# Will this change to a Trainium2 kernel pass its check?

The kernel runs 3 model parts in a row (glmedge, zamba, falcon3) on the 8 cores of one Trainium2 chip. It is written with Tile and Bass and kept as a source tree under src/, which a build step joins into one file. The check builds it, runs it in the instruction-level simulator with the race detector on, and compares the outputs with a reference. The source before the change passes.

## The change

~~~diff
--- a/src/common/arena.py
+++ b/src/common/arena.py
@@ -21,8 +21,11 @@
         return self.tensors[name]
 class Bank:
     def __init__(self, k, name, handle):
-        self.k, self.name = k, name
+        self.k, self.name, self.handle = k, name, handle
         self.f32, self.bf = handle[:], handle[:].bitcast(BF)
+    def resume(self):
+        self.k.now.used.setdefault(self.name, self.handle[:])
+        return self
     def free(self, *marks):
         self.k.last(self.name, *marks)
         self.k.held.discard(self.name)
--- a/src/common/ctx.py
+++ b/src/common/ctx.py
@@ -8,7 +8,7 @@
         engines = (nc.tensor, nc.scalar, nc.vector, nc.gpsimd)
         self.lanes = [Lane(tc, eng, name) for eng, name in zip(engines, ("pe", "act", "dve", "pool"))]
         self.pe, self.act, self.dve, self.pool = self.lanes
-        self.sp, self.now, self.held, self.qkv = nc.sync, None, set(), {}
+        self.sp, self.now, self.held, self.qkv, self.acc = nc.sync, None, set(), {}, None
         self.arena = Arena(nc, stack)
         self.stream = Stream(self)
         self.mm = Ring(self, self.arena.banks[0:4])
--- a/src/common/lanes.py
+++ b/src/common/lanes.py
@@ -31,7 +31,10 @@
             span = self.spans.setdefault(name, {})
             span.update((i, lane.count) for i, lane in enumerate(self.k.lanes) if lane.count > before[i])
     def ends_of(self, name):
-        return self.ends.get(name) or [(self.k.lanes[i], count) for i, count in self.spans[name].items()]
+        if name in self.ends:
+            return self.ends[name]
+        span = self.spans.get(name) or {i: lane.count for i, lane in enumerate(self.k.lanes) if lane.count}
+        return [(self.k.lanes[i], count) for i, count in span.items()]
 @contextmanager
 def section(k, name):
     for lane in k.lanes:
--- /dev/null
+++ b/src/common/warm.py
@@ -0,0 +1,7 @@
+def warm(k, n):
+    bank, taps = k.mm.hold(k.pe), k.t("cbias")
+    wide = taps[:].unsqueeze(1).broadcast_to([128, 4, 128])
+    for _ in range(n):
+        mm = k.pe.matmul(bank.f32.rearrange("p (a b) -> p a b", a=4), lhsT=k.t("ident")[:], rhs=wide, start=True, stop=True)
+    bank.free(k.pe.tick(mm))
+
--- a/src/glmedge/ffn.py
+++ b/src/glmedge/ffn.py
@@ -4,17 +4,18 @@
 def stats(k, b):
     r = k.t(f"r2{b}")[:, 0:1]
     k.now.post(f"r2{b}", norms.gathered(k, r, k.t(f"x1g{b}")[:, :, 256:258], c.D, c.EPS))
-def half(k, b, n):
-    t, now, r = k.t, k.now, k.t(f"r2{b}")[:, 0:1]
-    sil, part = t(f"sil{n}"), t(f"hid{b % 2}")[:, 384 * n : 384 * n + 384]
-    gate, full = product(k, b, f"wg{n}")
+def gate(k, b, n):
+    now, bank, full = k.now, *product(k, b, f"wg{n}")
     k.act.wait(full, *now.get(f"r2{b}"), *now.get(f"sil{n} read"))
-    ready = k.act.tick(k.act.activation(sil[:], gate.f32[:, 0:384], ACTF.Silu, scale=r))
-    gate.free(ready)
-    up, full = product(k, b, f"wu{n}")
-    k.dve.wait(full, ready, *now.get(f"hid{b % 2}{n} read"))
-    ready = k.dve.tick(k.dve.scalar_tensor_tensor(part, up.f32[:, 0:384], r, sil[:], ALU.mult, ALU.mult))
-    up.free(ready)
+    ready = k.act.tick(k.act.activation(k.t(f"sil{n}")[:], bank.f32[:, 0:384], ACTF.Silu, scale=k.t(f"r2{b}")[:, 0:1]))
+    bank.free(ready)
+    now.post(f"sil{n}", ready)
+def up(k, b, n):
+    now, bank, full = k.now, *product(k, b, f"wu{n}")
+    part = k.t(f"hid{b % 2}")[:, 384 * n : 384 * n + 384]
+    k.dve.wait(full, *now.get(f"sil{n}"), *now.get(f"r2{b}"), *now.get(f"hid{b % 2}{n} read"))
+    ready = k.dve.tick(k.dve.scalar_tensor_tensor(part, bank.f32[:, 0:384], k.t(f"r2{b}")[:, 0:1], k.t(f"sil{n}")[:], ALU.mult, ALU.mult))
+    bank.free(ready)
     now.post(f"sil{n} read", ready)
     now.post(f"hid{b % 2}{n}", ready)
     k.last(f"x1g{b}", full, *now.get(f"r2{b}"))
--- a/src/glmedge/qkv.py
+++ b/src/glmedge/qkv.py
@@ -9,10 +9,9 @@
         mm = k.pe.matmul(k.qkv[b].f32, lhsT=hT[:, 8 * h + ch, :], rhs=w[:, ch, :], start=h == ch == 0, stop=h == 1 and ch == 7)
     full = k.pe.tick(mm)
     k.last(f"wqkv{h}", full)
-    if h:
-        split(k, b, k.qkv[b], full)
-def split(k, b, bank, full):
-    t = k.t
+    k.now.post(f"qkv{b}", full)
+def split(k, b):
+    t, bank, full = k.t, k.qkv[b], k.now.get(f"qkv{b}")[0]
     r = t(f"r1{b}")[:, 0:1]
     heads, qkb = bank.f32[:, 0:384].rearrange("p (h e) -> p h e", h=3), t(f"qkb{b % 2}")
     k.act.wait(full, *k.now.get(f"r1{b}"), *k.now.get("rot0 read"))
--- a/src/schedule.py
+++ b/src/schedule.py
@@ -50,69 +50,74 @@
             do(enter.stats, b)
             do(qkv.products, b, 0)
         do(qkv.products, 0, 1)
+        do(qkv.split, 0)
         do(qkv.products, 1, 1)
         do(qkv.columns, 0)
         do(attend.scores, 0)
+        do(qkv.split, 1)
         do(attend.weigh, 0)
         do(qkv.products, 2, 1)
+        do(attend.turn, 0)
         do(qkv.columns, 1)
-        do(attend.turn, 0)
+        do(attend.mix, 0)
         do(attend.scores, 1)
-        do(attend.mix, 0)
+        do(qkv.split, 2)
         do(attend.weigh, 1)
         do(qkv.columns, 2)
+        do(attend.turn, 1)
         do(attend.scores, 2)
-        do(attend.turn, 1)
+        do(attend.mix, 1)
         do(attend.weigh, 2)
-        do(attend.mix, 1)
         do(attend.turn, 2)
         do(attend.mix, 2)
     for b in BLOCKS:
         x.gather(t(f"mixg{b}")[:].rearrange("p r h t -> p r (h t)"), t(f"mixs{b}")[:].rearrange("p h t -> p (h t)"))
     for b in BLOCKS:
         with section(k, f"project{b}") as do:
-            if b == 0:
-                do(project.product, 0)
-            if b < 2:
-                do(project.product, b + 1)
+            do(project.product, b)
             do(project.pack, b)
         x.gather(t(f"x1g{b}")[:], t(f"pay{b}")[:])
     issue("loads3", [k.stream.hold("x1g0"), *load.ffn(k, 1), *load.down(k), *load2.constants(k), *load2.first(k), *load2.gate(k)])
     issue("loads4", [*load3.keys(k, 0), *load3.keys(k, 1)])
     with section(k, "ffn01") as do:
         do(ffn.stats, 0)
-        do(ffn.half, 0, 0)
+        do(ffn.gate, 0, 0)
+        do(ffn.up, 0, 0)
         do(ffn.stats, 1)
-        do(ffn.half, 1, 0)
+        do(ffn.gate, 1, 0)
+        do(ffn.up, 1, 0)
         do(ffn.turn, 0, 0)
-        do(ffn.half, 0, 1)
+        do(ffn.gate, 0, 1)
+        do(ffn.up, 0, 1)
         do(ffn.turn, 1, 0)
-        do(ffn.half, 1, 1)
+        do(ffn.gate, 1, 1)
         do(ffn.turn, 0, 1)
+        do(ffn.up, 1, 1)
         do(down.product, 0)
         do(ffn.turn, 1, 1)
         do(ffn.stats, 2)
-        do(ffn.half, 2, 0)
+        do(ffn.gate, 2, 0)
+        do(ffn.up, 2, 0)
         do(down.product, 1)
         do(ffn.turn, 2, 0)
     for b in (0, 1):
         x.scatter(t(f"recv{b}")[:, :, 0:256], t(f"part{b % 2}")[:, :, 0:256])
     with section(k, "ffn2") as do:
         do(down.leave, 0)
-        do(ffn.half, 2, 1)
+        do(ffn.gate, 2, 1)
         do(down.pack, 0)
+        do(ffn.up, 2, 1)
+    x.gather(t("x1g0")[:], t("pay0")[:])
+    with section(k, "down2") as do:
         do(ffn.turn, 2, 1)
         do(down.product, 2)
         do(down.leave, 1)
         do(down.pack, 1)
-    x.gather(t("x1g0")[:], t("pay0")[:])
     x.scatter(t("recv2")[:, :, 0:256], t("part0")[:, :, 0:256])
     x.gather(t("x1g1")[:], t("pay1")[:])
-    for b in (0, 1):
-        x.rows(0, b, t(f"res2{b}")[:])
     setup.start(k)
     setup3.constants(k)
-    issue("loads5", [*load2.out(k), *load3.constants(k), *load3.products(k), *load3.out(k)])
+    issue("loads5", [k.stream.hold("x1g1"), *load2.out(k), *load3.constants(k), *load3.products(k), *load3.out(k)])
 def layer2(k):
     t, x, issue = k.t, k.exchange, k.stream.issue
     with section(k, "first") as do:
@@ -159,27 +164,29 @@
         do(scan.links, 1, 0)
         do(taps.weigh, 2)
         do(gate.leave, 0)
+        do(inproj.gate, 2)
         do(hand.hand)
     x.gather(t("h3g")[:], t("pay3")[:])
-    x.rows(1, 0, t("res30")[:])
+    for b in (0, 1):
+        x.rows(0, b, t(f"res2{b}")[:])
     with section(k, "products3") as do:
-        do(inproj.gate, 2)
         do(steps.sums, 2)
         do(taps.shift, 2)
-        do(keys.keys, 0)
+        do(scan.mix, 1, 0)
+        do(scan.fades, 1, 1)
+        do(scan.links, 1, 1)
         do(qkv3.products)
     x.gather(t("q3g")[:], t("q3s")[:])
+    x.rows(1, 0, t("res30")[:])
     issue("loads6", [*load3.keys(k, 2), *load3.values(k)])
     setup3.zeros(k)
     with section(k, "ssm1") as do:
-        do(scan.mix, 1, 0)
-        do(scan.fades, 1, 1)
-        do(scan.links, 1, 1)
+        do(scan.mix, 1, 1)
+        do(gate.combine, 1)
         do(taps.columns, 2)
         do(steps.rows, 2)
+        do(keys.keys, 0)
         do(keys.keys, 1)
-        do(scan.mix, 1, 1)
-        do(gate.combine, 1)
         do(scan.fades, 2, 0)
         do(scan.links, 2, 0)
         do(gate.turn, 1)
--- a/src/zamba/gate.py
+++ b/src/zamba/gate.py
@@ -4,8 +4,8 @@
 def combine(k, b):
     t, now, m = k.t, k.now, k.t("m")[:]
     k.dve.wait(*now.get("acc"), *now.get("vskip"), *now.get("m read"))
-    summed = k.dve.tick(k.dve.tensor_tensor(m, now.acc.f32, t("vskip")[:], ALU.add))
-    now.acc.free(summed)
+    summed = k.dve.tick(k.dve.tensor_tensor(m, k.acc.resume().f32, t("vskip")[:], ALU.add))
+    k.acc.free(summed)
     now.post("vskip read", summed)
     k.dve.wait(summed, *now.get(f"sz{b % 2}"))
     gated = k.dve.tick(k.dve.tensor_tensor(m, m, t(f"sz{b % 2}")[:], ALU.mult))
--- a/src/zamba/scan.py
+++ b/src/zamba/scan.py
@@ -36,11 +36,10 @@
 def mix(k, b, r):
     t, now, i = k.t, k.now, ring(b, r)
     mask = t(f"mask{i}")
-    if r == 0:
-        now.acc = k.mm.hold(k.pe)
+    k.acc = k.mm.hold(k.pe) if r == 0 else k.acc.resume()
     k.pe.wait(*now.get(f"mask{i}"), *now.get(f"vdt{r}"))
     for h in range(8):
-        out = now.acc.f32[:, h * 64 : (h + 1) * 64]
+        out = k.acc.f32[:, h * 64 : (h + 1) * 64]
         mm = k.pe.matmul(out, lhsT=mask[:, h, :], rhs=t("vdt")[:, r, h, :], start=r == h == 0, stop=r == b and h == 7)
     full = k.pe.tick(mm)
     now.post(f"mask{i} read", full)
~~~

## Review

The diff moves keys.keys for block 0 from section products3 to ssm1, moves rows calls, and adds a hold of x1g1 to loads5 in src/schedule.py. This look reads the schedule around those hunks: in which order do the sections, the exchanges and the issue call loads5 stand before the change?

~~~text
$ cat -n src/schedule.py | sed -n '84,163p'
84	        do(ffn.half, 0, 0)
85	        do(ffn.stats, 1)
86	        do(ffn.half, 1, 0)
87	        do(ffn.turn, 0, 0)
88	        do(ffn.half, 0, 1)
89	        do(ffn.turn, 1, 0)
90	        do(ffn.half, 1, 1)
91	        do(ffn.turn, 0, 1)
92	        do(down.product, 0)
93	        do(ffn.turn, 1, 1)
94	        do(ffn.stats, 2)
95	        do(ffn.half, 2, 0)
96	        do(down.product, 1)
97	        do(ffn.turn, 2, 0)
98	    for b in (0, 1):
99	        x.scatter(t(f"recv{b}")[:, :, 0:256], t(f"part{b % 2}")[:, :, 0:256])
100	    with section(k, "ffn2") as do:
101	        do(down.leave, 0)
102	        do(ffn.half, 2, 1)
103	        do(down.pack, 0)
104	        do(ffn.turn, 2, 1)
105	        do(down.product, 2)
106	        do(down.leave, 1)
107	        do(down.pack, 1)
108	    x.gather(t("x1g0")[:], t("pay0")[:])
109	    x.scatter(t("recv2")[:, :, 0:256], t("part0")[:, :, 0:256])
110	    x.gather(t("x1g1")[:], t("pay1")[:])
111	    for b in (0, 1):
112	        x.rows(0, b, t(f"res2{b}")[:])
113	    setup.start(k)
114	    setup3.constants(k)
115	    issue("loads5", [*load2.out(k), *load3.constants(k), *load3.products(k), *load3.out(k)])
116	def layer2(k):
117	    t, x, issue = k.t, k.exchange, k.stream.issue
118	    with section(k, "first") as do:
119	        do(inproj.stats, 0)
120	        do(inproj.narrow, 0)
121	        do(inproj.values, 0)
122	        do(steps.widths, 0)
123	        do(taps.weigh, 0)
124	        do(inproj.gate, 0)
125	        do(steps.sums, 0)
126	        do(taps.shift, 0)
127	        do(inproj.stats, 1)
128	        do(inproj.narrow, 1)
129	        do(taps.columns, 0)
130	        do(steps.rows, 0)
131	        do(steps.values, 0)
132	        do(down.leave, 2)
133	        do(inproj.values, 1)
134	        do(down.pack, 2)
135	        do(steps.widths, 1)
136	        do(scan.fades, 0, 0)
137	        do(scan.links, 0, 0)
138	        do(taps.weigh, 1)
139	        do(inproj.gate, 1)
140	    x.gather(t("x1g2")[:], t("pay2")[:])
141	    with section(k, "ssm0") as do:
142	        do(scan.mix, 0, 0)
143	        do(gate.combine, 0)
144	        do(steps.sums, 1)
145	        do(taps.shift, 1)
146	        do(inproj.stats, 2)
147	        do(inproj.narrow, 2)
148	        do(gate.turn, 0)
149	        do(taps.columns, 1)
150	        do(steps.rows, 1)
151	        do(steps.values, 1)
152	        do(gate.out, 0)
153	    x.scatter(t("recv0")[:], t("part0")[:])
154	    x.rows(0, 2, t("res22")[:])
155	    with section(k, "hand") as do:
156	        do(inproj.values, 2)
157	        do(steps.widths, 2)
158	        do(scan.fades, 1, 0)
159	        do(scan.links, 1, 0)
160	        do(taps.weigh, 2)
161	        do(gate.leave, 0)
162	        do(hand.hand)
163	    x.gather(t("h3g")[:], t("pay3")[:])
~~~

Before the change issue loads5 follows gather x1g1 in lines 108-115, and sections first, ssm0 and hand follow with rows(0, 2) at line 154. The diff moves keys.keys for block 0 out of products3 to ssm1. This look reads the rest of schedule.py: in which order do products3, the gather of q3g, loads6, zeros, ssm1 and the later sections stand?

~~~text
$ cat -n src/schedule.py | sed -n '163,240p'
163	    x.gather(t("h3g")[:], t("pay3")[:])
164	    x.rows(1, 0, t("res30")[:])
165	    with section(k, "products3") as do:
166	        do(inproj.gate, 2)
167	        do(steps.sums, 2)
168	        do(taps.shift, 2)
169	        do(keys.keys, 0)
170	        do(qkv3.products)
171	    x.gather(t("q3g")[:], t("q3s")[:])
172	    issue("loads6", [*load3.keys(k, 2), *load3.values(k)])
173	    setup3.zeros(k)
174	    with section(k, "ssm1") as do:
175	        do(scan.mix, 1, 0)
176	        do(scan.fades, 1, 1)
177	        do(scan.links, 1, 1)
178	        do(taps.columns, 2)
179	        do(steps.rows, 2)
180	        do(keys.keys, 1)
181	        do(scan.mix, 1, 1)
182	        do(gate.combine, 1)
183	        do(scan.fades, 2, 0)
184	        do(scan.links, 2, 0)
185	        do(gate.turn, 1)
186	        do(steps.values, 2)
187	        do(gate.out, 1)
188	    x.scatter(t("recv1")[:], t("part1")[:])
189	    issue("loads7", load3.keys(k, 3))
190	    for b in BLOCKS:
191	        x.store(0, b)
192	    with section(k, "scan2") as do:
193	        do(scan.mix, 2, 0)
194	        do(scan.fades, 2, 1)
195	        do(scan.links, 2, 1)
196	        do(qkv3.turned)
197	        do(keys.keys, 2)
198	        do(scan.mix, 2, 1)
199	        do(scan.fades, 2, 2)
200	        do(scan.links, 2, 2)
201	        do(qkv3.columns)
202	        do(keys.keys, 3)
203	        do(scan.mix, 2, 2)
204	        do(gate.combine, 2)
205	        do(attend3.scores)
206	        do(gate.turn, 2)
207	        do(attend3.turn)
208	        do(attend3.mix)
209	    x.gather(t("m3g")[:], t("m3s")[:])
210	    with section(k, "out2") as do:
211	        do(gate.out, 2)
212	        do(gate.leave, 1)
213	    x.scatter(t("recv2")[:], t("part0")[:])
214	    x.rows(1, 1, t("res31")[:])
215	    with section(k, "out3") as do:
216	        do(out3.out)
217	    x.gather(t("y3g")[:], t("y3s")[:])
218	    for b in (0, 1):
219	        x.store(1, b)
220	    k.sp.dma_start(out=k.outs[2].rearrange("i (r f) -> i r f", r=8), in_=t("y3g")[:])
221	    with section(k, "end") as do:
222	        do(gate.leave, 2)
223	    x.rows(1, 2, t("res32")[:])
224	    x.store(1, 2)
~~~

Lines 165-174 show issue loads6 with load3.keys(k, 2) after products3 and before ssm1, so the diff puts keys.keys for block 0 behind that issue in program order. Line 34 of src/common/lanes.py, changed in the diff, chooses between ends and spans. How do section and ends_of record when a tile is finished?

~~~text
$ cat -n src/common/lanes.py | sed -n '1,80p'
1	from contextlib import contextmanager
2	class Lane:
3	    def __init__(self, tc, eng, name):
4	        self.eng, self.sem = eng, tc.alloc_semaphore(name)
5	        self.start()
6	    def __getattr__(self, name):
7	        return getattr(self.eng, name)
8	    def start(self):
9	        self.count, self.seen = 0, {}
10	    def tick(self, inst):
11	        inst.then_inc(self.sem, 1)
12	        self.count += 1
13	        return self, self.count
14	    def wait(self, *marks):
15	        for lane, count in filter(None, marks):
16	            if self.seen.get(id(lane), 0) < count:
17	                self.eng.wait_ge(lane.sem, count)
18	                self.seen[id(lane)] = count
19	class Section:
20	    def __init__(self, k):
21	        self.k, self.used, self.ends, self.spans, self.marks = k, {}, {}, {}, {}
22	        self.stage = set()
23	    def post(self, name, *marks):
24	        self.marks[name] = marks
25	    def get(self, name):
26	        return self.marks.get(name, ())
27	    def do(self, stage, *args):
28	        before, self.stage = [lane.count for lane in self.k.lanes], set()
29	        stage(self.k, *args)
30	        for name in self.stage:
31	            span = self.spans.setdefault(name, {})
32	            span.update((i, lane.count) for i, lane in enumerate(self.k.lanes) if lane.count > before[i])
33	    def ends_of(self, name):
34	        return self.ends.get(name) or [(self.k.lanes[i], count) for i, count in self.spans[name].items()]
35	@contextmanager
36	def section(k, name):
37	    for lane in k.lanes:
38	        lane.start()
39	    done, k.now = {}, Section(k)
40	    with k.tc.tile_critical(name=name, done=done):
41	        yield k.now.do
42	        for lane in k.lanes:
43	            if lane.count:
44	                done[lane.sem, lane.count] = []
45	        for tensor, whole in k.now.used.items():
46	            for lane, count in k.now.ends_of(tensor):
47	                done.setdefault((lane.sem, count), []).append(whole)
48	    k.now = None
~~~

Lines 35-48 of lanes.py show that a section is one tile_critical whose done map lists each used tensor under the counts that ends_of returns; by line 21 a new Section starts with empty marks. The diff adds resume to Bank in src/common/arena.py and carries k.acc across sections. How do hold, Ring and Arena choose banks, and where is a bank entered in used?

~~~text
$ cat -n src/common/arena.py | sed -n '1,80p'
1	from concourse import mybir
2	from src.common.types import BF, F32, P
3	KB = 1024
4	BASE, SIZE = 16512, 212_800
5	class Arena:
6	    def __init__(self, nc, stack):
7	        self.nc, self.tensors, self.spans = nc, {}, {}
8	        left = nc._sbuf_addr_for_side("left")
9	        stack.enter_context(nc.sbuf_tensor("arena", [P, BASE - left + SIZE], mybir.dt.uint8))
10	        self.banks = [nc.alloc_psum_tensor(f"bank{i}", [P, 512], F32) for i in range(8)]
11	    def place(self, name, offset, shape, dtype=BF):
12	        size = 4 if dtype == F32 else 2
13	        for n in shape[1:]:
14	            size *= n
15	        assert offset % 32 == 0 and offset + size <= SIZE, (name, offset, size)
16	        assert name not in self.tensors, name
17	        self.spans[name] = (offset, offset + size)
18	        self.tensors[name] = self.nc.alloc_sbuf_tensor_at(name, list(shape), dtype, offset=BASE + offset)
19	        return self.tensors[name]
20	    def __getitem__(self, name):
21	        return self.tensors[name]
22	class Bank:
23	    def __init__(self, k, name, handle):
24	        self.k, self.name = k, name
25	        self.f32, self.bf = handle[:], handle[:].bitcast(BF)
26	    def free(self, *marks):
27	        self.k.last(self.name, *marks)
28	        self.k.held.discard(self.name)
29	class Ring:
30	    def __init__(self, k, banks):
31	        self.k, self.banks, self.turn = k, banks, 0
32	    def hold(self, lane):
33	        handle = self.banks[self.turn % len(self.banks)]
34	        self.turn += 1
35	        name = handle.name
36	        assert name not in self.k.held, f"{name} is still in use"
37	        self.k.held.add(name)
38	        self.k.now.used[name] = handle[:]
39	        lane.wait(*self.k.now.ends.get(name, ()))
40	        return Bank(self.k, name, handle)
~~~

In src/common/ctx.py the diff shows Ring built over arena banks 0 to 3, and held as a set. Where do t, last, held and stream get their meaning, and how does a section enter a tensor in used and stage?

~~~text
$ cat -n src/common/ctx.py | sed -n '1,60p'
1	from src.common.arena import Arena, Ring
2	from src.common.lanes import Lane
3	from src.common.stream import Stream
4	class Ctx:
5	    def __init__(self, tc, ins, outs, stack):
6	        nc = tc.nc
7	        self.tc, self.nc, self.ins, self.outs, self.stack = tc, nc, ins, outs, stack
8	        engines = (nc.tensor, nc.scalar, nc.vector, nc.gpsimd)
9	        self.lanes = [Lane(tc, eng, name) for eng, name in zip(engines, ("pe", "act", "dve", "pool"))]
10	        self.pe, self.act, self.dve, self.pool = self.lanes
11	        self.sp, self.now, self.held, self.qkv = nc.sync, None, set(), {}
12	        self.arena = Arena(nc, stack)
13	        self.stream = Stream(self)
14	        self.mm = Ring(self, self.arena.banks[0:4])
15	        self.tr = Ring(self, self.arena.banks[4:6])
16	        self.sm = Ring(self, self.arena.banks[6:8])
17	    def t(self, name):
18	        if self.now:
19	            self.now.used[name] = self.arena[name][:]
20	            self.now.stage.add(name)
21	        return self.arena[name]
22	    def last(self, name, *marks):
23	        self.now.ends[name] = marks
~~~

Arena lines 29-40 show hold asserting that the next bank is not held, so a carried acc bank can be refused after three further mm holds; ctx lines 17-21 enter tiles in used and stage. The diff also puts keys.keys block 0 behind load3.keys(k, 2). Where are load3.keys, keys.keys, mm.hold and the last calls defined or made in src?

~~~text
$ grep -rnE 'def keys|load3|mm\.hold|product\(k|k\.last\("|def (stream|issue|hold)|kcache|"k[0-9]|kt\{' src
src/schedule.py:8:from src.falcon3 import load as load3
src/schedule.py:81:    issue("loads4", [*load3.keys(k, 0), *load3.keys(k, 1)])
src/schedule.py:115:    issue("loads5", [*load2.out(k), *load3.constants(k), *load3.products(k), *load3.out(k)])
src/schedule.py:172:    issue("loads6", [*load3.keys(k, 2), *load3.values(k)])
src/schedule.py:189:    issue("loads7", load3.keys(k, 3))
src/common/partial.py:2:def product(k, name, xT, weight, chunks, *marks):
src/common/partial.py:5:        bank = k.mm.hold(k.pe)
src/common/partial.py:28:    bank = k.mm.hold(k.pe)
src/common/arena.py:32:    def hold(self, lane):
src/common/stream.py:6:    def issue(self, name, loads, lane=None):
src/common/stream.py:25:    def hold(self, tensor):
src/zamba/inproj.py:7:def product(k, b, name, n):
src/zamba/inproj.py:8:    x, w, bank = k.t(f"x1g{b}"), k.t(name), k.mm.hold(k.pe)
src/zamba/inproj.py:18:    bank, full = product(k, b, "ws2", 136)
src/zamba/inproj.py:27:    bank, full = product(k, b, "wv2", c.VAL)
src/zamba/inproj.py:34:    bank, full = product(k, b, "wz2", c.VAL)
src/zamba/gate.py:26:    full, ends = partial.product(k, name, t("mT"), "wo2", c.OCH, *now.get("mT"))
src/zamba/taps.py:20:        bank = k.mm.hold(k.pe)
src/zamba/scan.py:40:        now.acc = k.mm.hold(k.pe)
src/glmedge/down.py:4:def product(k, b):
src/glmedge/down.py:7:    full, ends = partial.product(k, f"part{i}", k.t(f"hidT{i}"), "wd", c.FCH, *ready)
src/glmedge/project.py:4:def product(k, b):
src/glmedge/project.py:5:    t, mix, bank = k.t, k.t(f"mixg{b}"), k.mm.hold(k.pe)
src/glmedge/ffn.py:10:    gate, full = product(k, b, f"wg{n}")
src/glmedge/ffn.py:14:    up, full = product(k, b, f"wu{n}")
src/glmedge/ffn.py:21:def product(k, b, name):
src/glmedge/ffn.py:22:    x, w, bank = k.t(f"x1g{b}"), k.t(name), k.mm.hold(k.pe)
src/glmedge/attend.py:7:    banks = [k.mm.hold(k.pe), k.mm.hold(k.pe)] if b == 2 else [k.sm.hold(k.pe)] * 2
src/glmedge/attend.py:48:    t, bank, i = k.t, k.mm.hold(k.pe), b % 2
src/glmedge/qkv.py:6:        k.qkv[b] = k.mm.hold(k.pe)
src/falcon3/hand.py:17:    k.last("pay3", ready, square)
src/falcon3/attend.py:15:    t, bank = k.t, k.mm.hold(k.pe)
src/falcon3/attend.py:55:    t, bank = k.t, k.mm.hold(k.pe)
src/falcon3/attend.py:77:    k.last("m3s", ready)
src/falcon3/load.py:6:def keys(k, piece):
src/falcon3/qkv.py:6:    t, x, bank = k.t, k.t("h3g"), k.mm.hold(k.pe)
src/falcon3/qkv.py:16:    k.last("q3s", ready)
src/falcon3/out.py:4:    t, bank = k.t, k.mm.hold(k.pe)
src/falcon3/out.py:17:    k.last("y3s", ready)
src/falcon3/keys.py:2:def keys(k, piece):
~~~

The grep shows mm holds in partial, inproj, taps line 20, scan line 40 and falcon3 qkv line 6, and defines load3.keys at src/falcon3/load.py line 6. The order of loads6 against the moved keys.keys for block 0 needs its tiles. Which tile does load3.keys(k, 2) write, and does it differ from the tile of piece 0?

~~~text
$ cat -n src/falcon3/load.py | sed -n '1,40p'
1	from src.common.loads import rows
2	from src.falcon3 import config as c
3	def constants(k):
4	    for name in ("cos", "sin"):
5	        yield f"{name}3", k.t(f"{name}3")[:], k.ins[f"falcon3_{name}"][0, :].partition_broadcast(c.SEQ)
6	def keys(k, piece):
7	    past = k.ins["falcon3_k_past"][4 * piece : 4 * piece + 4, 0]
8	    yield f"kc{piece % 2}", k.t(f"kc{piece % 2}")[:], past.rearrange("b (p j) e -> p b j e", j=2)
9	def products(k):
10	    for first, wide, name in ((0, 256, "q"), (256, 128, "k"), (384, 128, "v")):
11	        yield "w3", k.t("w3")[:, :, first : first + wide], rows(k.ins[f"falcon3_w_{name}"])
12	def out(k):
13	    yield "wo3", k.t("wo3")[:], rows(k.ins["falcon3_w_o"])
14	def values(k):
15	    yield "vc", k.t("vc")[:], k.ins["falcon3_v_past"][:, 0].rearrange("b (p j) e -> p b j e", j=2)
~~~

Line 8 of load.py uses the index piece % 2, so pieces 0 and 2 both land in tile kc0, while the diff places keys.keys block 0 after loads6. The grep put issue at line 6 and hold at line 25 of src/common/stream.py. Does issue run the load in place in program order, or defer it behind later readers?

~~~text
$ cat -n src/common/stream.py | sed -n '1,40p'
1	class Stream:
2	    DEPTH = 16
3	    def __init__(self, k):
4	        self.k, self.turn = k, 0
5	        self.sems = [k.tc.alloc_semaphore(f"load{i}") for i in range(self.DEPTH)]
6	    def issue(self, name, loads, lane=None):
7	        k, done, landed, held = self.k, {}, {}, []
8	        queue = lane.eng if lane else k.sp
9	        with k.nc.allow_non_contiguous_dma(reason="columns of weights and small constants"):
10	            with k.tc.tile_critical(name=name, done=done):
11	                for tensor, place, source in loads:
12	                    if source is None:
13	                        queue.keepalive_nop([queue.lower_ap(place)])
14	                        held.append(k.arena[tensor][:])
15	                        continue
16	                    sem = self.sems[self.turn % self.DEPTH]
17	                    self.turn += 1
18	                    before = landed.get(id(sem), 0)
19	                    if before:
20	                        queue.wait_ge(sem, before)
21	                    queue.dma_start(out=place, in_=source).then_inc(sem, 16)
22	                    landed[id(sem)] = before + 16
23	                    done.setdefault((sem, before + 16), []).extend([k.arena[tensor][:], *held])
24	                    held = []
25	    def hold(self, tensor):
26	        place = self.k.arena[tensor][:]
27	        return tensor, place, None
~~~

Lines 10-23 of stream.py emit each dma_start at the point of the issue, inside the tile_critical of that issue, with no deferral there; lines 12-15 take a hold, such as x1g1 in loads5, with a keepalive_nop, and line 23 adds the held tensor to the done list of the next load. The reader of kc0 is still unread. Which tiles does keys.keys at src/falcon3/keys.py line 2 read for block 0, and what does its result go into?

~~~text
$ cat -n src/falcon3/keys.py | sed -n '1,40p'
1	from src.common.types import P
2	def keys(k, piece):
3	    kc, kT, marks = k.t(f"kc{piece % 2}"), k.t(f"kT{piece // 2}"), []
4	    for pair in range(2):
5	        bank = k.tr.hold(k.pe)
6	        for b in range(2):
7	            for e in range(2):
8	                for j in range(2):
9	                    at = ((b * 2 + e) * 2 + j) * P
10	                    flip = k.pe.transpose(bank.bf[:, at : at + P], kc[:, 2 * pair + b, j, e * P : (e + 1) * P], k.t("ident")[:])
11	        full = k.pe.tick(flip)
12	        lane, copy = ((k.dve, k.dve.tensor_copy), (k.act, k.act.copy))[pair]
13	        at = piece % 2 * 4 + 2 * pair
14	        lane.wait(full)
15	        marks.append(lane.tick(copy(kT[:, at : at + 2, :, :], bank.bf.rearrange("p (b e s) -> p b e s", b=2, e=2))))
16	        bank.free(marks[-1])
17	    k.now.post(f"kT{piece}", *marks)
18	    k.last(f"kc{piece % 2}", full)
~~~

Lines 3 to 15 of keys.py read kc0 and copy it to kT0[:, 0:4] for piece 0, so the moved stage sees the piece 2 data. Still open are the moved rows calls on res20 and res21, and mask tiles of scan. Where do res2, res3, rows, kc, kT and mask stand in src?

~~~text
$ grep -rnE 'res2|res\{|res3|def rows|def store|"?kc[01{]|kT|mask|"x1g|vdt|k\.last\(name' src
src/schedule.py:42:    buffers = [t(f"{name}{b}")[:] for name in ("mixg", "x1g", "recv") for b in BLOCKS] + [t(n)[:] for n in ("h3g", "q3g", "m3g", "y3g")]
src/schedule.py:79:        x.gather(t(f"x1g{b}")[:], t(f"pay{b}")[:])
src/schedule.py:80:    issue("loads3", [k.stream.hold("x1g0"), *load.ffn(k, 1), *load.down(k), *load2.constants(k), *load2.first(k), *load2.gate(k)])
src/schedule.py:108:    x.gather(t("x1g0")[:], t("pay0")[:])
src/schedule.py:110:    x.gather(t("x1g1")[:], t("pay1")[:])
src/schedule.py:112:        x.rows(0, b, t(f"res2{b}")[:])
src/schedule.py:140:    x.gather(t("x1g2")[:], t("pay2")[:])
src/schedule.py:154:    x.rows(0, 2, t("res22")[:])
src/schedule.py:164:    x.rows(1, 0, t("res30")[:])
src/schedule.py:214:    x.rows(1, 1, t("res31")[:])
src/schedule.py:223:    x.rows(1, 2, t("res32")[:])
src/common/exchange.py:16:    def rows(self, layer, b, mine):
src/common/exchange.py:18:    def store(self, layer, b):
src/common/loads.py:1:def rows(w):
src/common/payload.py:18:    k.last(name, square, ready)
src/zamba/inproj.py:6:    k.now.post(f"r3{b}", norms.gathered(k, r, k.t(f"x1g{b}")[:, :, 256:258], c.D, c.EPS))
src/zamba/inproj.py:8:    x, w, bank = k.t(f"x1g{b}"), k.t(name), k.mm.hold(k.pe)
src/zamba/inproj.py:13:    k.last(name, full)
src/zamba/inproj.py:14:    k.last(f"x1g{b}", full, *k.now.get(f"r3{b}"))
src/zamba/gate.py:31:    k.last(name, *ends, stat)
src/zamba/gate.py:39:    ready = k.dve.tick(k.dve.scalar_tensor_tensor(t(f"res3{b}")[:], bank.f32[:, 0:256], r, t(f"res2{b}")[:], ALU.mult, ALU.add))
src/zamba/gate.py:41:    k.now.post(f"res3{b}", ready)
src/zamba/plan.py:22:        a.place(f"mask{i}", m.A5 + 4096 + i * 2048, [P, 8, P])
src/zamba/plan.py:27:    a.place("vdt", m.A5 + 8192, [P, 3, 8, 64])
src/zamba/plan.py:36:        a.place(f"res3{b}", m.A7 + 1536 + b * 512, [P, 256])
src/zamba/steps.py:14:    k.dve.wait(*now.get("step"), *now.get("vdt ready"))
src/zamba/steps.py:40:def rows(k, b):
src/zamba/steps.py:54:    ready = k.dve.tick(k.dve.tensor_tensor(t("vdt")[:, b, :, :], v, wide(t("step")[:, 4, :]), ALU.mult))
src/zamba/steps.py:55:    now.post("vdt ready", ready)
src/zamba/steps.py:56:    now.post(f"vdt{b}", ready)
src/zamba/scan.py:30:    k.dve.wait(ready, *now.get(f"fade{i}"), *now.get(f"mask{i} read"))
src/zamba/scan.py:32:    ready = k.dve.tick(k.dve.tensor_tensor(t(f"mask{i}")[:], t(f"fade{i}")[:], both, ALU.mult))
src/zamba/scan.py:35:    now.post(f"mask{i}", ready)
src/zamba/scan.py:38:    mask = t(f"mask{i}")
src/zamba/scan.py:41:    k.pe.wait(*now.get(f"mask{i}"), *now.get(f"vdt{r}"))
src/zamba/scan.py:44:        mm = k.pe.matmul(out, lhsT=mask[:, h, :], rhs=t("vdt")[:, r, h, :], start=r == h == 0, stop=r == b and h == 7)
src/zamba/scan.py:46:    now.post(f"mask{i} read", full)
src/glmedge/down.py:13:    x2 = k.t(f"res2{b}")[:]
src/glmedge/down.py:17:    k.now.post(f"res2{b}", ready)
src/glmedge/down.py:19:    x2 = k.t(f"res2{b}")[:]
(69 lines in all)
~~~

The printed part of the grep shows rows at line 16 of src/common/exchange.py, res2 named in zamba gate.py line 39 and glmedge down.py lines 13 and 19, and masks waited in scan.py line 41; it shows kc and kT no further. The moved rows calls could block a queue. Does rows read or write res20, and what does gather wait for?

~~~text
$ cat -n src/common/exchange.py | sed -n '1,60p'
1	from src.common.types import GROUP, RAW
2	class Exchange:
3	    def __init__(self, k, buffers, rounds):
4	        self.k, self.turn = k, 0
5	        self.cc = k.stack.enter_context(k.tc.collective(replica_groups=GROUP, shared_outs=buffers, sems=rounds))
6	    def send(self, out, src, **pattern):
7	        out, src = out.bitcast(RAW), src.bitcast(RAW)
8	        sem = self.cc.sems[self.turn]
9	        self.turn += 1
10	        inc = self.cc.remote_dma_broadcast_einops(out, src, remote_sem=sem, **pattern)
11	        self.cc.wait_inc(sem, inc, acquire=[out])
12	    def gather(self, out, mine):
13	        self.send(out, mine, repeat="R p f -> S p R f")
14	    def scatter(self, out, parts):
15	        self.send(out, parts, rearrange="R p S f -> S p R f")
16	    def rows(self, layer, b, mine):
17	        self.gather(self.k.y[layer][b], mine)
18	    def store(self, layer, b):
19	        out = self.k.outs[layer][b * 128 : (b + 1) * 128, :]
20	        rows = self.k.y[layer][b].rearrange("p r f -> r p f")
21	        self.k.sp.dma_start(out=out.rearrange("p (r f) -> r p f", r=8), in_=rows)
~~~

Lines 16-17 of exchange.py make rows a gather of the tile it is given into k.y, which takes the next semaphore of a turn counter (lines 8-9), so moving it shifts which round it uses. Placement is open for res2, k.y, kc0, kT0 and the collective sems. Where are these placed, in which offsets, and how many rounds does the collective receive?

~~~text
$ grep -rnE 'place\(f?"(res2|y|kc|kT|vc|hidT|out)|k\.y\b|rounds|Exchange\(|A[0-9]+ *=|A[0-9]+, |do\(keys|place\(name' src
src/schedule.py:30:    k.y = [[k.nc.dram_tensor(f"y{layer}_{b}", [128, 8, 256], BF)[:] for b in BLOCKS] for layer in range(2)]
src/schedule.py:43:    k.exchange = Exchange(k, buffers + k.y[0] + k.y[1], 25)
src/schedule.py:169:        do(keys.keys, 0)
src/schedule.py:180:        do(keys.keys, 1)
src/schedule.py:197:        do(keys.keys, 2)
src/schedule.py:202:        do(keys.keys, 3)
src/common/consts.py:9:        a.place(name, offset, [P, P])
src/common/plan.py:6:A1 = CONST + 12288
src/common/plan.py:7:A2 = A1 + 13056
src/common/plan.py:8:A3 = A2 + 8704
src/common/plan.py:9:A4 = A3 + 13056
src/common/plan.py:10:A5 = A4 + 13056
src/common/plan.py:11:A6 = A5 + 11520
src/common/plan.py:12:A7 = A6 + 7680
src/common/plan.py:13:A8 = A7 + 6144
src/common/plan.py:14:A9 = A8 + 6528
src/common/exchange.py:3:    def __init__(self, k, buffers, rounds):
src/common/exchange.py:5:        self.cc = k.stack.enter_context(k.tc.collective(replica_groups=GROUP, shared_outs=buffers, sems=rounds))
src/common/exchange.py:17:        self.gather(self.k.y[layer][b], mine)
src/common/exchange.py:20:        rows = self.k.y[layer][b].rearrange("p r f -> r p f")
src/build.py:181:    def place(name):
src/build.py:191:            place(name)
src/zamba/plan.py:30:    a.place("mT", m.A7, [P, c.OCH, P])
src/glmedge/plan.py:6:    for i, at in enumerate((m.A2, m.A2 + 4096, m.W_D)):
src/glmedge/plan.py:25:        a.place(f"hidT{i}", m.A6 + 4608 + i * 1536, [P, c.FCH, P])
src/glmedge/plan.py:38:    a.place("x_sl", m.A7, [P, 3, c.SLICE])
src/glmedge/plan.py:41:        a.place(f"res2{b}", m.A7 + 4608 + b * 512, [P, c.SLICE])
src/glmedge/plan.py:44:        a.place(name, s + 32 * i, [P, 8], F32)
src/glmedge/plan.py:48:    a.place("tree", m.A5, [P, 4, 256], F32)
src/glmedge/plan.py:53:    a.place("junk", m.A9, [P, 512])
src/falcon3/plan.py:7:    a.place("vc", m.CACHE_V, [P, c.MINE, 2, c.HD])
src/falcon3/plan.py:9:        a.place(f"kc{i}", m.CACHE_K + i * 4096, [P, 4, 2, c.HD])
src/falcon3/plan.py:10:        a.place(f"kT{i}", m.KT + i * 8192, [P, 8, 2, c.PAST])
src/falcon3/plan.py:16:    a.place("y3g", m.G_3 + 10496, [c.SEQ, 8, 256])
src/falcon3/plan.py:28:    a.place("y3s", o + 11872, [c.SEQ, 256])
src/falcon3/plan.py:33:    a.place("kTn", o + 1376, [P, 2, c.MINE])
~~~

The last grep showed k.y as dram tensors (schedule.py line 30), 25 rounds (line 43), res2 at A7 + 4608 + 512b, and kc as two buffers 4096 bytes apart (falcon3/plan.py line 9); exchange.py line 5 passes that number to the collective as sems. The kc0 overwrite is settled by lines already read.

## Verdict

1. The change moves keys.keys(k, 0) from products3 to ssm1, carries the acc bank across sections, splits the ffn halves and delays rows calls.
2. Key cache: load.py line 8 and falcon3/plan.py line 9 give pieces 0 and 2 one tile, kc0. Before, loads4 filled it, keys.keys(0) read it in products3 (schedule.py line 169), then loads6 refilled it (line 172). Now loads6 stands ahead of the reader. stream.py lines 10-23 emit the transfers at the issue.
3. The accesses likely remain ordered by Tile: piece 0, then piece 2, then the read. keys.py lines 3-15 therefore put piece 2 into kT0[:, 0:4], where piece 0 belongs. The tile name kc0 does not tell pieces 0 and 2 apart, and keys.keys waits for no mark of a piece, so nothing there waits for ever.
4. acc bank: hold refuses a held bank (arena.py line 36). Between mix(1, 0) and combine(1) the printed mm holds show qkv3.products (falcon3 qkv.py line 6), so the ring of four does not come round. resume enters the bank in used.
5. rows goes through gather to a dram tensor (schedule.py line 30); the 25 rounds remain, as the number of sends is unchanged.
6. Open: who else lies on res20 and res21, from A7 + 4608 on, while rows is delayed, the empty-ends branch of ends_of, and the internals of the collective. None would restore piece 0.
7. Step 3 weighs most: the attention scores of layer 3 use wrong keys.

Forecast: wrong values.

## The check

~~~text
tile_stack_glmedge_zamba_falcon3.py: 41 modules, 1472 lines
Relative error of output 0 in the simulator: 4.263e-03
Relative error of output 1 in the simulator: 6.463e-03
Relative error of output 2 in the simulator: 1.604e-01
E   AssertionError: relative error 1.603983e-01 > 2e-2 in output 2
E   assert 0.1603983139694267 < 0.02
1 failed
~~~

## Finding the cause

The result names output 2 alone beyond the limit, 1.604e-01 against 2e-2, with outputs 0 and 1 below it, which agrees with a wrong key cache; it does not itself name kc0. The changed src/schedule.py now has the moved lines. Where exactly do loads6, keys.keys block 0 and loads7 stand in it?

~~~text
$ cat -n src/schedule.py | sed -n '168,222p'
168	        do(hand.hand)
169	    x.gather(t("h3g")[:], t("pay3")[:])
170	    for b in (0, 1):
171	        x.rows(0, b, t(f"res2{b}")[:])
172	    with section(k, "products3") as do:
173	        do(steps.sums, 2)
174	        do(taps.shift, 2)
175	        do(scan.mix, 1, 0)
176	        do(scan.fades, 1, 1)
177	        do(scan.links, 1, 1)
178	        do(qkv3.products)
179	    x.gather(t("q3g")[:], t("q3s")[:])
180	    x.rows(1, 0, t("res30")[:])
181	    issue("loads6", [*load3.keys(k, 2), *load3.values(k)])
182	    setup3.zeros(k)
183	    with section(k, "ssm1") as do:
184	        do(scan.mix, 1, 1)
185	        do(gate.combine, 1)
186	        do(taps.columns, 2)
187	        do(steps.rows, 2)
188	        do(keys.keys, 0)
189	        do(keys.keys, 1)
190	        do(scan.fades, 2, 0)
191	        do(scan.links, 2, 0)
192	        do(gate.turn, 1)
193	        do(steps.values, 2)
194	        do(gate.out, 1)
195	    x.scatter(t("recv1")[:], t("part1")[:])
196	    issue("loads7", load3.keys(k, 3))
197	    for b in BLOCKS:
198	        x.store(0, b)
199	    with section(k, "scan2") as do:
200	        do(scan.mix, 2, 0)
201	        do(scan.fades, 2, 1)
202	        do(scan.links, 2, 1)
203	        do(qkv3.turned)
204	        do(keys.keys, 2)
205	        do(scan.mix, 2, 1)
206	        do(scan.fades, 2, 2)
207	        do(scan.links, 2, 2)
208	        do(qkv3.columns)
209	        do(keys.keys, 3)
210	        do(scan.mix, 2, 2)
211	        do(gate.combine, 2)
212	        do(attend3.scores)
213	        do(gate.turn, 2)
214	        do(attend3.turn)
215	        do(attend3.mix)
216	    x.gather(t("m3g")[:], t("m3s")[:])
217	    with section(k, "out2") as do:
218	        do(gate.out, 2)
219	        do(gate.leave, 1)
220	    x.scatter(t("recv2")[:], t("part0")[:])
221	    x.rows(1, 1, t("res31")[:])
222	    with section(k, "out3") as do:
~~~

Line 181 refills kc0 with piece 2 ahead of line 188, which reads it for piece 0, and loads7 stands at line 196 behind that reader. setup3.zeros at line 182 also lies between and is unread. Which tiles does it write, and what sets the base of KT, CACHE_K and CACHE_V?

~~~text
$ grep -rnE 'def zeros|memset|m\.KT|KT =|CACHE_K|CACHE_V' src
src/schedule.py:41:        k.pool.memset(t(f"pay{b}")[:], 0.0)
src/common/consts.py:4:    k.pool.memset(out, start)
src/common/consts.py:19:    k.pool.memset(t("ones")[:], 1.0)
src/common/consts.py:26:    k.pool.memset(t("mhalf")[:], -0.5)
src/common/consts.py:27:    k.pool.memset(t("sel3")[:], 1.0)
src/common/plan.py:2:W_Z2, W_O2, W_3, KT = W_QKV, W_G, W_G + 16384, W_G + 32768
src/common/plan.py:3:CACHE_V, CACHE_K, W_O3 = W_U1, W_O1, W_D + 16384
src/zamba/setup.py:8:    k.pool.memset(t("rsp")[:], 0.0)
src/zamba/setup.py:10:        k.pool.memset(t(f"part{i}")[:, :, 256:272], 0.0)
src/falcon3/setup.py:9:    pool.memset(own, 0.0)
src/falcon3/setup.py:13:    pool.memset(t("pay3")[:], 0.0)
src/falcon3/setup.py:14:def zeros(k):
src/falcon3/setup.py:16:        k.pool.memset(k.t(name)[:], 0.0)
src/falcon3/plan.py:7:    a.place("vc", m.CACHE_V, [P, c.MINE, 2, c.HD])
src/falcon3/plan.py:9:        a.place(f"kc{i}", m.CACHE_K + i * 4096, [P, 4, 2, c.HD])
src/falcon3/plan.py:10:        a.place(f"kT{i}", m.KT + i * 8192, [P, 8, 2, c.PAST])
~~~

The grep puts KT at W_G + 32768, the caches at W_U1 and W_O1, and zeros at line 14 of src/falcon3/setup.py, with a memset of a name at line 16. The names themselves were not shown. Does zeros write kc or kT tiles, which would be a second cause for output 2?

~~~text
$ cat -n src/falcon3/setup.py | sed -n '1,20p'
1	from concourse import bass
2	from src.common.consts import NEG, select
3	from src.common.types import ALU
4	from src.falcon3 import config as c
5	def constants(k):
6	    t, pool = k.t, k.pool
7	    select(k, t("pick")[:], -1, -2, 1, ALU.is_equal, 0.0, 1.0)
8	    own = t("own")[:].rearrange("p (j i) -> p j i", j=c.TILES)
9	    pool.memset(own, 0.0)
10	    pool.affine_select(own, own, [[-32, c.TILES], [-2, c.EACH]], ALU.is_ge, NEG, base=0, channel_multiplier=1)
11	    pool.affine_select(own, own, [[32, c.TILES], [2, c.EACH]], ALU.is_ge, NEG, base=1, channel_multiplier=-1)
12	    pool.tensor_copy(t("half")[:], t("ident")[0 : c.SEQ, bass.ds(k.pool_id % 2 * c.MINE, c.MINE)])
13	    pool.memset(t("pay3")[:], 0.0)
14	def zeros(k):
15	    for name in ("qbd", "pbd", "qall"):
16	        k.pool.memset(k.t(name)[:], 0.0)
~~~

Lines 14-16 of falcon3/setup.py answer that zeros writes qbd, pbd and qall by name, neither kc nor kT, so it names no second write of the keys. The open point is the refill of kc0 ahead of its reader. Does output 2 come within 2e-2 once load3.keys(k, 2) is issued behind ssm1, together with piece 3?

The check names output 2 with relative error 1.604e-01 against a limit of 2e-2, and outputs 0 and 1 stay below it. load.py line 8 writes pieces 0 and 2 into the same tile, kc0. In the changed src/schedule.py the issue loads6 at line 181 loads piece 2 there, and keys.keys for piece 0 follows at line 188. stream.py line 21 emits the transfer where issue is called, so the order is piece 0 loaded by loads4, piece 2 loaded over it, then the read. keys.py line 15 copies piece 2 into the four places of kT0 that belong to piece 0. The change set this off by moving do(keys.keys, 0) from products3 into ssm1 without moving the refill of its tile.

~~~diff
--- a/src/schedule.py
+++ b/src/schedule.py
@@ -178,7 +178,7 @@
         do(qkv3.products)
     x.gather(t("q3g")[:], t("q3s")[:])
     x.rows(1, 0, t("res30")[:])
-    issue("loads6", [*load3.keys(k, 2), *load3.values(k)])
+    issue("loads6", load3.values(k))
     setup3.zeros(k)
     with section(k, "ssm1") as do:
         do(scan.mix, 1, 1)
@@ -193,7 +193,7 @@
         do(steps.values, 2)
         do(gate.out, 1)
     x.scatter(t("recv1")[:], t("part1")[:])
-    issue("loads7", load3.keys(k, 3))
+    issue("loads7", [*load3.keys(k, 2), *load3.keys(k, 3)])
     for b in BLOCKS:
         x.store(0, b)
     with section(k, "scan2") as do:
~~~

The check likely passes: piece 0 is transposed in ssm1 before piece 2 refills kc0, and scan2 still reads pieces 2 and 3 after loads7. Output 2 likely falls below 2e-2, and outputs 0 and 1 likely keep their present errors.

~~~text
tile_stack_glmedge_zamba_falcon3.py: 41 modules, 1472 lines
Relative error of output 0 in the simulator: 4.263e-03
Relative error of output 1 in the simulator: 6.463e-03
Relative error of output 2 in the simulator: 7.217e-03
1 passed
~~~

The fix was run again with one part left out at a time (lines of the changed kernel):
- src/schedule.py:181: needed; without it: E   AssertionError: relative error 1.603983e-01 > 2e-2 in output 2
- src/schedule.py:196: needed; without it: E   AssertionError: relative error 1.496551e-01 > 2e-2 in output 2

## Why

In src/falcon3/load.py line 8, pieces 0 and 2 of the key cache share tile kc0. The change moved keys.keys for piece 0 into ssm1, behind the issue loads6, which loads piece 2. Piece 2 therefore replaced piece 0 before piece 0 was read, and src/falcon3/keys.py line 15 copied it into the part of kT0 meant for piece 0. Output 2 failed at 1.604e-01; with piece 2 loaded in loads7, behind ssm1, it passed at 7.217e-03. Leaving out the edit to loads6 brought back 1.603983e-01, and leaving out the edit to loads7, so that piece 2 was never loaded, gave 1.496551e-01.

In the source before the change and in the passing fix, do(keys.keys, 0) stood ahead of the load of piece 2 into kc0 in src/schedule.py; in the change as first checked it stood behind.

Read before the verdict: src/schedule.py:84-163, src/schedule.py:163-240, src/common/lanes.py:1-80, src/common/arena.py:1-80, src/common/ctx.py:1-60, src/falcon3/load.py:1-40, src/common/stream.py:1-40, src/falcon3/keys.py:1-40, src/common/exchange.py:1-60.
